# Will this change to a Trainium2 kernel pass its check?

The kernel runs 3 model parts in a row (granite350, mixerl, yuan) on the 8 cores of one Trainium2 chip. It is written with Tile and Bass and kept as a source tree under src/, which a build step joins into one file. The check builds it, runs it in the instruction-level simulator with the race detector on, and compares the outputs with a reference. The source before the change passes.

## The change

~~~diff
--- a/src/granite350/front.py
+++ b/src/granite350/front.py
@@ -55,7 +55,7 @@
     for h in range(2):
         S.pe.wait(S.dve, flipped[h])
         done = accumulate(S, nc, ar.bank(2)[:, 0:256], [(m.hT[:, i, :], w[:, i, :]) for i in range(4 * h, 4 * h + 4)], first=h == 0, last=h == 1)
-    warm.keep(S, nc, k, 5, 14)
+    warm.keep(S, nc, k, 5, 22)
     S.dve.wait(S.pe, done)
     S.dve.wait(S.pool, r1)
     a, b = m.rope_a[:, 0:256], m.rope_b[:, 0:256]
--- a/src/granite350/mlp.py
+++ b/src/granite350/mlp.py
@@ -103,7 +103,7 @@
 def output(S, nc, k, e):
     m, own = k.g, rows(e, True)
     k.y0_ready = []
-    for n, (line, eng) in enumerate(((S.dve, nc.vector), (S.pool, nc.gpsimd))):
+    for n, (line, eng) in enumerate(((S.dve, nc.vector), ((S.pool, nc.gpsimd), (S.dve, nc.vector))[e])):
         half = slice(512 * n, 512 * n + 512)
         k.y0_ready.append((line, line.settle(eng.tensor_tensor(m.y0[own, half], m.got[own, half], m.x1[own, half], op=ALU.add))))
         S.leave(line, m.y0, m.got, m.x1)
--- a/src/granite350/order.py
+++ b/src/granite350/order.py
@@ -19,7 +19,8 @@
         query.run(S, nc, k)
     for out, src in ((g.kall, g.kr), (g.vall, g.v)):
         ex.send(out[:], src[:], **rows_to_all)
-    k.stream.batch("w_o1", gains[1], rows, *own, "w_down1", sent=(g.kr, g.v))
+    k.stream.batch("w_q1", sent=(g.kr,))
+    k.stream.batch("w_o1", gains[1], rows, *own, "w_down1", sent=(g.v,))
     with k.beats.section("granite_own") as S:
         attention.run(S, nc, k)
         mixout.run(S, nc, k)
--- a/src/mixerl/channels.py
+++ b/src/mixerl/channels.py
@@ -3,29 +3,30 @@
 from src.common.types import ACT, BF, F32
 from src.mixerl import config as C
 from src.yuan import fold as yuan_fold
-NORM_BANKS = (4, 5, 4)
+NORM_BANKS = (6, 7, 6)
 def factors(S, nc, k):
     m, c = k.m, k.consts
     for j in range(C.TILES):
         last = nc.vector.bn_aggr(m.small[:, 16 * j : 16 * j + 2], m.x2full[:, :, 384 + 12 * j : 396 + 12 * j].bitcast(F32))
     came = S.dve.mark(last)
     S.pe.wait(S.dve, came)
-    warm.keep(S, nc, k, 7, 12)
+    warm.keep(S, nc, k, 5, 12)
     S.pool.wait(S.dve, came)
     var = m.small[:, 0 : 16 * C.TILES].rearrange("p (j s) -> p j s", s=16)[:, :, 1]
     S.dve.wait(S.pool, norms.rsqrt(S, nc, var, var, 1.0, C.EPS, c.half[:].broadcast_to((128, C.TILES))))
-def norm(S, nc, k, tiles):
-    m, c, ar = k.m, k.consts, k.arena
-    for j in tiles:
-        src = m.x2full[:, :, 128 * j : 128 * j + 128]
-        h = S.dve.mark(norms.apply(nc, m.hj[j][:].rearrange("p (c f) -> p c f", c=8), src, m.small[:, 16 * j : 16 * j + 2]))
-        S.pe.wait(S.dve, h)
-        out = ar.bank(NORM_BANKS[j]).bitcast(BF)
-        cols = m.hj[j][:].rearrange("p (q i) -> p i q", i=8)
-        t = transpose.blocks(S, nc, c.ident, [out[:, 128 * i : 128 * i + 128] for i in range(8)], [cols[:, i, :] for i in range(8)])
-        line, copy = ((S.act, nc.scalar.copy), (S.dve, nc.vector.tensor_copy))[j > 0]
-        line.wait(S.pe, t)
-        k.hT_ready[j] = (line, line.mark(copy(m.hT[:, :, 128 * j : 128 * j + 128], out.rearrange("p (i t) -> p i t", i=8))))
+def apply(S, nc, k, j):
+    m = k.m
+    src = m.x2full[:, :, 128 * j : 128 * j + 128]
+    return S.dve.mark(norms.apply(nc, m.hj[j][:].rearrange("p (c f) -> p c f", c=8), src, m.small[:, 16 * j : 16 * j + 2]))
+def turn(S, nc, k, j, normed):
+    m, c = k.m, k.consts
+    S.pe.wait(S.dve, normed)
+    out = k.arena.bank(NORM_BANKS[j]).bitcast(BF)
+    cols = m.hj[j][:].rearrange("p (q i) -> p i q", i=8)
+    t = transpose.blocks(S, nc, c.ident, [out[:, 128 * i : 128 * i + 128] for i in range(8)], [cols[:, i, :] for i in range(8)])
+    line, copy = ((S.act, nc.scalar.copy), (S.dve, nc.vector.tensor_copy))[j > 0]
+    line.wait(S.pe, t)
+    k.hT_ready[j] = (line, line.mark(copy(m.hT[:, :, 128 * j : 128 * j + 128], out.rearrange("p (i t) -> p i t", i=8))))
 def up(S, nc, k, group):
     m, ar = k.m, k.arena
     w = k.stream.tiles["m_up"]
@@ -57,24 +58,26 @@
     k.hT_ready = {}
     scaled = yuan_fold.scale(S, nc, k, 3)
     factors(S, nc, k)
-    norm(S, nc, k, C.FIRST)
+    for j in C.FIRST:
+        turn(S, nc, k, j, apply(S, nc, k, j))
+    normed = apply(S, nc, k, 2)
     S.dve.wait(S.act, scaled)
     yuan_fold.add(S, nc, k, 3)
     up(S, nc, k, C.FIRST)
+    turn(S, nc, k, 2, normed)
     for j in C.FIRST:
         down(S, nc, k, j)
     k.gelu_done = []
-    S.leave(S.pe, m.hT, c.ident, c.zeros, k.stream.tiles["m_up"], *ar.pairs[0:2], *m.hj[0:2])
+    S.leave(S.pe, m.hT, c.ident, c.zeros, k.stream.tiles["m_up"], *ar.pairs[0:2], *m.hj)
     S.leave(S.act, m.hT, m.gc, m.b_up, *ar.pairs[0:2])
-    S.leave(S.dve, m.x2full, m.hT, m.small, *ar.pairs[0:2], *m.hj[0:2])
+    S.leave(S.dve, m.x2full, m.hT, m.small, *ar.pairs[0:2], *m.hj)
     S.leave(S.pool, m.small, c.half)
 def last(S, nc, k):
-    m, c, ar = k.m, k.consts, k.arena
-    norm(S, nc, k, C.LAST)
+    m, ar = k.m, k.arena
+    k.hT_ready = {j: (S.act, 0) for j in C.LAST}
     up(S, nc, k, C.LAST)
     k.gelu_done = []
     nc.scalar.preload_act_table(ACT.Silu)
-    S.leave(S.pe, m.hT, m.gc, c.ident, k.stream.tiles["m_up"], *ar.pairs[0:3], m.hj[2])
+    S.leave(S.pe, m.hT, m.gc, k.stream.tiles["m_up"], *ar.pairs[0:2])
     S.leave(S.act, m.gc, m.b_up, *ar.pairs[0:2])
-    S.leave(S.dve, m.x2full, m.hT, m.small, m.hj[2], ar.pairs[2])
 
--- a/src/mixerl/order.py
+++ b/src/mixerl/order.py
@@ -25,8 +25,10 @@
     with section("granite_late_down") as S:
         mlp.late_down(S, nc, k)
     yuan_fold.section(k, 2, 3)
+    with section("yuan_pad") as S:
+        yuan_hidden.pad_weights(S, nc, k)
     ex.pair(g.got[mlp.rows(mlp.LATE, True), :], g.part[mlp.rows(mlp.LATE, False), :])
-    warm.waiting(k, 6, 12)
+    warm.waiting(k, 5, 12)
     k.stream.batch("y_in6", sent=(m.x2b,))
     with section("mixer_channels") as S:
         channels.first(S, nc, k)
@@ -35,19 +37,17 @@
     k.stream.batch("y_in7", sent=m.part[0:2])
     with section("mixer_last") as S:
         channels.last(S, nc, k)
-    yuan_fold.section(k, 4, 5)
-    warm.waiting(k, 7, 8)
+    with section("granite_late_output") as S:
+        mlp.output(S, nc, k, mlp.LATE)
     with section("mixer_output") as S:
         output.first(S, nc, k)
     ex.gather_rows(m.y1[0], m.y1o[0])
-    with section("yuan_pad") as S:
-        yuan_hidden.pad_weights(S, nc, k)
     k.stream.batch("y_down2", sent=m.y1o[0:1])
     with section("mixer_down2") as S:
         channels.down(S, nc, k, 2)
     ex.scatter(m.got[2], m.part[2])
-    yuan_fold.section(k, 5, 8)
-    with section("granite_late_output") as S:
-        mlp.output(S, nc, k, mlp.LATE)
-    warm.waiting(k, 7, 20)
+    with section("yuan_fold7") as S:
+        yuan_fold.on_pool(S, nc, k, 7)
+    yuan_fold.section(k, 4, 7)
+    warm.waiting(k, 7, 16)
 
--- a/src/yuan/fold.py
+++ b/src/yuan/fold.py
@@ -15,6 +15,12 @@
     w, first, second = _halves(k, i)
     S.dve.mark(nc.vector.scalar_tensor_tensor(first, first, k.g_y[:, i : i + 1], second, op0=ALU.mult, op1=ALU.add))
     S.leave(S.dve, w, k.consts.cols)
+def on_pool(S, nc, k, i):
+    w, first, second = _halves(k, i)
+    S.pool.settle(nc.gpsimd.tensor_scalar(second, second, k.g_y[:, 8 + i : 9 + i], None, op0=ALU.mult))
+    S.pool.settle(nc.gpsimd.tensor_scalar(first, first, k.g_y[:, i : i + 1], None, op0=ALU.mult))
+    S.pool.mark(nc.gpsimd.tensor_tensor(first, first, second, op=ALU.add))
+    S.leave(S.pool, w, k.consts.cols)
 def section(k, a, b, scaled=False):
     with k.beats.section(f"yuan_fold{a}") as S:
         for i in range(a, b):
--- a/src/yuan/plan.py
+++ b/src/yuan/plan.py
@@ -37,5 +37,5 @@
         for q in range(2):
             a, n = C.HID[2 * i + q]
             parts.append((w["w_down"][a : a + n, :], lambda t, q=q, n=n: t[0:n, q, :]))
-        stream.add(f"y_down{i}", [128, 2, C.DIM], parts, slot=(11, 12, 10)[i])
+        stream.add(f"y_down{i}", [128, 2, C.DIM], parts, slot=(11, 10, 12)[i])
 
~~~

## Review

The change touches src/granite350, src/mixerl and src/yuan, with the orders of the first two. Which files make up src/, so that the places of memory, streams and warm-up banks can be found?

~~~text
$ wc -l src/*
    1 src/NAME
  206 src/build.py
   41 src/common/arena.py
   50 src/common/consts.py
   42 src/common/exchange.py
    5 src/common/matmul.py
   22 src/common/norms.py
    7 src/common/reduce.py
   38 src/common/section.py
   34 src/common/stream.py
    4 src/common/transpose.py
    5 src/common/types.py
   11 src/common/warm.py
   52 src/granite350/attention.py
    7 src/granite350/config.py
   70 src/granite350/front.py
   24 src/granite350/keys.py
   64 src/granite350/mixout.py
  109 src/granite350/mlp.py
   38 src/granite350/order.py
   67 src/granite350/plan.py
   56 src/granite350/probs.py
   52 src/granite350/query.py
   13 src/granite350/rope.py
   28 src/granite350/scores.py
   11 src/main.py
   79 src/mixerl/channels.py
    5 src/mixerl/config.py
   20 src/mixerl/fold.py
   10 src/mixerl/hand.py
   52 src/mixerl/order.py
   17 src/mixerl/output.py
   39 src/mixerl/plan.py
   35 src/mixerl/tokens.py
   19 src/results.py
   12 src/schedule.py
   46 src/setup.py
    5 src/yuan/config.py
   21 src/yuan/fold.py
   73 src/yuan/hidden.py
   34 src/yuan/norm.py
   24 src/yuan/order.py
    8 src/yuan/output.py
   40 src/yuan/plan.py
 1596 total
~~~

The list shows 1596 lines over small files, with src/common holding the shared machinery. Which lines make up the Section helper in src/common/section.py?

~~~text
$ grep -rnE . src/common/section.py
1:class Line:
2:    def __init__(self, eng, sem):
3:        self.eng, self.sem, self.n, self.met = eng, sem, 0, {}
4:    def mark(self, inst):
5:        inst.then_inc(self.sem, 1)
6:        self.n += 1
7:        return self.n
8:    def settle(self, inst):
9:        self.wait(self, self.mark(inst))
10:        return self.n
11:    def wait(self, line, n):
12:        if n > self.met.get(line, 0):
13:            self.eng.wait_ge(line.sem, n)
14:            self.met[line] = n
15:class Section:
16:    def __init__(self, tc, sems, name):
17:        self.tc, self.name, self.done = tc, name, {}
18:        nc = tc.nc
19:        self.pe, self.act, self.dve, self.pool = (Line(e, s) for e, s in zip((nc.tensor, nc.scalar, nc.vector, nc.gpsimd), sems))
20:    def __enter__(self):
21:        self.body = self.tc.tile_critical(name=self.name, done=self.done)
22:        self.body.__enter__()
23:        return self
24:    def __exit__(self, *exc):
25:        for line in (self.pe, self.act, self.dve, self.pool):
26:            if line.n:
27:                self.done.setdefault((line.sem, line.n), [])
28:        return self.body.__exit__(*exc)
29:    def leave(self, line, *tensors):
30:        if line.n:
31:            self.done.setdefault((line.sem, line.n), []).extend(t[:] for t in tensors)
32:class Beats:
33:    def __init__(self, tc):
34:        self.tc, self.k = tc, 0
35:        self.sets = [[tc.alloc_semaphore(f"{e}{i}") for e in ("pe", "act", "dve", "pool")] for i in range(2)]
36:    def section(self, name):
37:        self.k += 1
38:        return Section(self.tc, self.sets[self.k % 2], name)
~~~

The section lines show two alternating sets of four semaphores. How does src/common/stream.py place weights into slots, and on which semaphores do its batches run?

~~~text
$ cat -n src/common/stream.py | sed -n '1,34p'
1	from src.common.arena import SLOT, SLOTS
2	from src.common.types import BF
3	RINGS = 16
4	class Stream:
5	    def __init__(self, arena, tc):
6	        self.tc, self.nc, self.arena, self.n, self.batches = tc, tc.nc, arena, 0, 0
7	        self.sems = [tc.alloc_semaphore(f"ring{i}") for i in range(RINGS)]
8	        self.plan, self.tiles = [], {}
9	    def add(self, name, shape, parts, slot=None):
10	        self.plan.append((name, shape, parts, len(self.plan) % SLOTS if slot is None else slot))
11	    def batch(self, *items, sent=()):
12	        self.batches += 1
13	        done = {}
14	        with self.tc.tile_critical(name=f"stream{self.batches}", done=done):
15	            if sent:
16	                self.nc.sync.clobber_nop([self.nc.sync.lower_ap(b[:]) for b in sent])
17	            for item in items:
18	                for eng, tile, sem, copies in self._upto(item) if isinstance(item, str) else [item]:
19	                    for out, src in copies:
20	                        eng.dma_start(out=out, in_=src).then_inc(sem, 16)
21	                    done.setdefault((sem, 16 * len(copies)), []).extend([tile[:], *(b[:] for b in sent)])
22	                    sent = ()
23	    def place(self, n):
24	        name, shape, parts, slot = self.plan[n]
25	        if name not in self.tiles:
26	            self.tiles[name] = self.arena.place(name, shape, BF, SLOT * slot)
27	        return self.tiles[name]
28	    def _upto(self, last):
29	        name = None
30	        while name != last:
31	            name, shape, parts, slot = self.plan[self.n]
32	            tile = self.place(self.n)
33	            yield self.nc.sync, tile, self.sems[self.n % RINGS], [(part(tile), src) for src, part in parts]
34	            self.n += 1
~~~

stream.py shows sixteen ring semaphores chosen by plan index, with sent tiles named by a nop on sync. What does src/common/arena.py give as slot size and bank layout?

~~~text
$ cat -n src/common/arena.py | sed -n '1,41p'
1	from src.common.types import F32, U8
2	SLOT, SLOTS = 8192, 13
3	RING, CONST, RECV, WORK = 0, 106496, 110592, 163328
4	END = 212832
5	CELLS = dict(
6	    x=2048, y0=2048, hT=2048, rope_a=4096, rope_b=4096, kr=512, v=512, qr=2048, vx=4160, kT=8192, qT=4096, p=4096,
7	    mixT=2048, mixN=2048, small=512, small2=512, xs=2080, xo=2080, part=2048,
8	)
9	class Arena:
10	    def __init__(self, nc, stack):
11	        self.nc = nc
12	        self.base = -(-nc.sbuf_base // 32) * 32
13	        stack.enter_context(nc.sbuf_tensor("arena", [128, END], U8))
14	        at, self.cells = WORK, {}
15	        for name, size in CELLS.items():
16	            self.cells[name] = (at, at + size)
17	            at += size
18	        assert at <= END, at
19	        self.pairs = [nc.alloc_psum_tensor(f"pair{i}", [128, 1024], F32) for i in range(4)]
20	    def place(self, name, shape, dtype, offset):
21	        return self.nc.alloc_sbuf_tensor_at(name, list(shape), dtype, offset=self.base + offset)
22	    def cell(self, cell, name, shape, dtype, at=0, wide=False):
23	        a, b = self.cells[cell]
24	        size = 4 if dtype == F32 else 2
25	        for d in shape[1:]:
26	            size *= d
27	        assert wide or a + at + size <= b, (name, at, size)
28	        return self.place(name, shape, dtype, a + at)
29	    def bank(self, i):
30	        return self.pairs[i // 2][:, 512 * (i % 2) : 512 * (i % 2) + 512]
31	class Region:
32	    def __init__(self, arena, start, end):
33	        self.arena, self.at, self.end = arena, start, end
34	    def __call__(self, name, shape, dtype, size):
35	        n = size
36	        for d in shape[1:]:
37	            n *= d
38	        t = self.arena.place(name, shape, dtype, self.at)
39	        self.at += -(-n // 32) * 32
40	        assert self.at <= self.end, (name, self.at, self.end)
41	        return t
~~~

Slots are 8192 bytes in a ring of 13, and bank i lies in pair i // 2, so banks 6 and 7 are pair 3. What banks and memory do factors, norm, up, down, first and last of src/mixerl/channels.py use, and which accesses does each leave?

~~~text
$ cat -n src/mixerl/channels.py | sed -n '1,79p'
1	from src.common import norms, transpose, warm
2	from src.common.matmul import accumulate
3	from src.common.types import ACT, BF, F32
4	from src.mixerl import config as C
5	from src.yuan import fold as yuan_fold
6	NORM_BANKS = (4, 5, 4)
7	def factors(S, nc, k):
8	    m, c = k.m, k.consts
9	    for j in range(C.TILES):
10	        last = nc.vector.bn_aggr(m.small[:, 16 * j : 16 * j + 2], m.x2full[:, :, 384 + 12 * j : 396 + 12 * j].bitcast(F32))
11	    came = S.dve.mark(last)
12	    S.pe.wait(S.dve, came)
13	    warm.keep(S, nc, k, 7, 12)
14	    S.pool.wait(S.dve, came)
15	    var = m.small[:, 0 : 16 * C.TILES].rearrange("p (j s) -> p j s", s=16)[:, :, 1]
16	    S.dve.wait(S.pool, norms.rsqrt(S, nc, var, var, 1.0, C.EPS, c.half[:].broadcast_to((128, C.TILES))))
17	def norm(S, nc, k, tiles):
18	    m, c, ar = k.m, k.consts, k.arena
19	    for j in tiles:
20	        src = m.x2full[:, :, 128 * j : 128 * j + 128]
21	        h = S.dve.mark(norms.apply(nc, m.hj[j][:].rearrange("p (c f) -> p c f", c=8), src, m.small[:, 16 * j : 16 * j + 2]))
22	        S.pe.wait(S.dve, h)
23	        out = ar.bank(NORM_BANKS[j]).bitcast(BF)
24	        cols = m.hj[j][:].rearrange("p (q i) -> p i q", i=8)
25	        t = transpose.blocks(S, nc, c.ident, [out[:, 128 * i : 128 * i + 128] for i in range(8)], [cols[:, i, :] for i in range(8)])
26	        line, copy = ((S.act, nc.scalar.copy), (S.dve, nc.vector.tensor_copy))[j > 0]
27	        line.wait(S.pe, t)
28	        k.hT_ready[j] = (line, line.mark(copy(m.hT[:, :, 128 * j : 128 * j + 128], out.rearrange("p (i t) -> p i t", i=8))))
29	def up(S, nc, k, group):
30	    m, ar = k.m, k.arena
31	    w = k.stream.tiles["m_up"]
32	    for j in group:
33	        S.pe.wait(*k.hT_ready[j])
34	    cols = slice(128 * group[0], 128 * group[-1] + 128)
35	    k.gelu_done = []
36	    for n in range(4):
37	        out = ar.bank(n)[:, 0 : 128 * len(group)]
38	        t = accumulate(S, nc, out, [(w[:, i, 128 * n : 128 * n + 128], m.hT[:, i, cols]) for i in range(8)])
39	        S.act.wait(S.pe, t)
40	        k.gelu_done.append(S.act.mark(nc.scalar.activation(m.gc[:, n, cols], out, ACT.Gelu_apprx_tanh, bias=m.b_up[:, n : n + 1])))
41	def down(S, nc, k, j):
42	    m, ar = k.m, k.arena
43	    w = k.stream.tiles["m_down"]
44	    for mark in k.gelu_done:
45	        S.pe.wait(S.act, mark)
46	    for n in range(2):
47	        out = ar.bank(4 + 2 * (j % 2) + n)
48	        t = accumulate(S, nc, out, [(m.gc[:, q, 128 * j : 128 * j + 128], w[:, q, 512 * n : 512 * n + 512]) for q in range(4)])
49	        line, copy = ((S.act, nc.scalar.copy), (S.dve, nc.vector.tensor_copy))[n]
50	        line.wait(S.pe, t)
51	        line.mark(copy(m.part[j][:, 4 * n : 4 * n + 4, :], out.rearrange("p (c f) -> p c f", c=4)))
52	    S.leave(S.pe, m.gc, w, ar.pairs[2 + j % 2])
53	    S.leave(S.act, m.part[j], ar.pairs[2 + j % 2])
54	    S.leave(S.dve, m.part[j], ar.pairs[2 + j % 2])
55	def first(S, nc, k):
56	    m, c, ar = k.m, k.consts, k.arena
57	    k.hT_ready = {}
58	    scaled = yuan_fold.scale(S, nc, k, 3)
59	    factors(S, nc, k)
60	    norm(S, nc, k, C.FIRST)
61	    S.dve.wait(S.act, scaled)
62	    yuan_fold.add(S, nc, k, 3)
63	    up(S, nc, k, C.FIRST)
64	    for j in C.FIRST:
65	        down(S, nc, k, j)
66	    k.gelu_done = []
67	    S.leave(S.pe, m.hT, c.ident, c.zeros, k.stream.tiles["m_up"], *ar.pairs[0:2], *m.hj[0:2])
68	    S.leave(S.act, m.hT, m.gc, m.b_up, *ar.pairs[0:2])
69	    S.leave(S.dve, m.x2full, m.hT, m.small, *ar.pairs[0:2], *m.hj[0:2])
70	    S.leave(S.pool, m.small, c.half)
71	def last(S, nc, k):
72	    m, c, ar = k.m, k.consts, k.arena
73	    norm(S, nc, k, C.LAST)
74	    up(S, nc, k, C.LAST)
75	    k.gelu_done = []
76	    nc.scalar.preload_act_table(ACT.Silu)
77	    S.leave(S.pe, m.hT, m.gc, c.ident, k.stream.tiles["m_up"], *ar.pairs[0:3], m.hj[2])
78	    S.leave(S.act, m.gc, m.b_up, *ar.pairs[0:2])
79	    S.leave(S.dve, m.x2full, m.hT, m.small, m.hj[2], ar.pairs[2])
~~~

The channels lines raise a first hazard: turn for tile 2 leaves a DVE copy out of bank 6, and down for tile 1 writes bank 4 + 2 * 1 + 0 = 6 with its printed PE waits on gelu_done alone. Does accumulate in src/common/matmul.py add a wait that decides this?

~~~text
$ grep -rnE . src/common/matmul.py
1:def accumulate(S, nc, out, pairs, first=True, last=True):
2:    n = len(pairs)
3:    for i, (lhsT, rhs) in enumerate(pairs):
4:        inst = nc.tensor.matmul(out, lhsT=lhsT, rhs=rhs, start=first and i == 0, stop=last and i == n - 1)
5:    return S.pe.mark(inst)
~~~

accumulate adds no wait, and the PE waits in channels.py stand at lines 12, 22, 33 and 45. A second hazard is the stream: the change adds a batch up to w_q1 and exchanges slots 10 and 12 of y_down1 and y_down2. It needs the entries that come first in the stream plan. Which granite entries, w_q1 among them, does src/granite350/plan.py add and in which order?

~~~text
$ cat -n src/granite350/plan.py | sed -n '1,67p'
1	from types import SimpleNamespace
2	from src.common.arena import RECV
3	from src.common.types import BF, F32
4	ORDER = "(h p k) -> p h k"
5	def tensors(ar):
6	    def at(cell, name, shape, dtype=BF, at=0):
7	        return ar.cell(cell, "g_" + name, shape, dtype, at)
8	    return SimpleNamespace(
9	        x=at("x", "x", [128, 1024]),
10	        y0=at("y0", "y0", [128, 1024]),
11	        hT=at("hT", "hT", [128, 8, 128]),
12	        rope_a=at("rope_a", "rope_a", [128, 1024], F32),
13	        rope_b=at("rope_b", "rope_b", [128, 1024], F32),
14	        kr=at("kr", "kr", [128, 256]),
15	        v=at("v", "v", [128, 256]),
16	        qr=at("qr", "qr", [128, 1024]),
17	        vx=at("vx", "vx", [128, 8, 4, 65]),
18	        kT=at("kT", "kT", [128, 4, 8, 128]),
19	        kTp=ar.place("g_kTp", [128, 4, 6, 128], BF, RECV + 36928),
20	        qT=at("qT", "qT", [128, 4, 8, 4, 16]),
21	        p=[at("p", f"p{i}", [128, 512], at=1024 * i) for i in range(4)],
22	        mixT=at("mixT", "mixT", [128, 2, 4, 128]),
23	        mixN=at("mixN", "mixN", [128, 2, 4, 2, 64]),
24	        small=at("small", "small", [128, 64], F32),
25	        mrow=at("small", "mrow", [128, 16], at=256),
26	        junk0=at("mixT", "junk0", [128, 1024]),
27	        x1=at("rope_a", "x1", [128, 1024], F32),
28	        hidT=at("rope_b", "hidT", [128, 4, 4, 128]),
29	        x1b=at("qr", "x1b", [128, 1024]),
30	        xs=[at(cell, f"xs{e}", [128, 8, 64]) for e, cell in enumerate(("xo", "part"))],
31	        xr=[ar.place(f"g_xr{e}", [128, 8, 64], BF, RECV + 28736 + 1024 * e) for e in range(2)],
32	        xT=[at("hT", "xT0", [128, 8, 128]), at("qT", "xT1", [128, 8, 128], at=2048)],
33	        got=ar.place("g_got", [128, 1024], BF, RECV),
34	        fr=ar.place("g_fr", [128, 1], F32, RECV + 30784),
35	        fo=at("small2", "fo", [128, 1], F32, 448),
36	        sg=[at("p", f"sg{i}", [128, 512], F32, 2048 * i) for i in range(2)],
37	        hid=[at("mixN", f"hid{i}", [128, 512], at=1024 * i) for i in range(2)],
38	        junk=at("qT", "junk", [128, 1024]),
39	        part=at("xs", "part", [128, 1024]),
40	        kall=ar.place("g_kall", [128, 8, 256], BF, RECV),
41	        vall=ar.place("g_vall", [128, 8, 256], BF, RECV + 4096),
42	    )
43	def tile(x, t):
44	    return x.rearrange("p (h c k) -> p h k c", h=2, k=4)[:, t // 4, t % 4, :]
45	def loads(stream, w):
46	    def rows(name, h, cols=slice(0, 1024)):
47	        return w[name].rearrange("(h p k) n -> p h k n", h=2, k=4)[:, h, :, cols]
48	    def narrow(name):
49	        part = (w[name].rearrange("(h p k) n -> p h (k n)", h=2, k=4), lambda t: t[:].rearrange("p (h k) n -> p h (k n)", h=2))
50	        stream.add(name, [128, 8, 256], [part])
51	    def queries(n):
52	        parts = [(rows("w_q", h, slice(512 * n, 512 * n + 512)), lambda t, h=h: t[:, 4 * h : 4 * h + 4, :]) for h in range(2)]
53	        stream.add(f"w_q{n}", [128, 8, 512], parts)
54	    narrow("w_k")
55	    queries(0)
56	    narrow("w_v")
57	    queries(1)
58	    wo = w["w_o"].rearrange("(kp kv g e) n -> kp kv e g n", kp=2, kv=2, g=4)
59	    for kp in range(2):
60	        stream.add(f"w_o{kp}", [128, 4, 1024], [(wo[kp, kv], lambda t, kv=kv: t[64 * kv : 64 * kv + 64]) for kv in range(2)])
61	    for name in ("w_gate", "w_up"):
62	        for h in range(2):
63	            stream.add(f"{name}{h}", [128, 4, 1024], [(rows(name, h), lambda t: t[:])])
64	def loads_down(stream, w):
65	    down = w["w_down"].rearrange("(f p k) n -> f p k n", f=2, k=4)
66	    for f in range(2):
67	        stream.add(f"w_down{f}", [128, 4, 1024], [(down[f], lambda t: t[:])])
~~~

Stream entries without an explicit slot take index modulo 13, while the y_down entries name slots. In which order does src/setup.py join the plan files?

~~~text
$ cat -n src/setup.py | sed -n '1,46p'
1	from types import SimpleNamespace
2	from src.common.arena import CONST, RECV, Arena, Region
3	from src.common.consts import Consts
4	from src.common.exchange import Exchange
5	from src.common.section import Beats
6	from src.common.stream import Stream
7	from src.common.types import BF
8	from src.granite350 import config as granite_config
9	from src.granite350 import plan as granite_plan
10	from src.mixerl import plan as mixer_plan
11	from src.yuan import plan as yuan_plan
12	def build(tc, ins, stack):
13	    nc = tc.nc
14	    k = SimpleNamespace(nc=nc)
15	    k.arena = ar = Arena(nc, stack)
16	    k.w = {n.removeprefix("granite350_"): v for n, v in ins.items() if n.startswith("granite350_")}
17	    mw = {n.removeprefix("mixerl_"): v for n, v in ins.items() if n.startswith("mixerl_")}
18	    yw = {n.removeprefix("yuan_"): v for n, v in ins.items() if n.startswith("yuan_")}
19	    k.g, k.m, k.y = granite_plan.tensors(ar), mixer_plan.tensors(ar), yuan_plan.tensors(ar)
20	    region = Region(ar, CONST, RECV)
21	    k.consts = c = Consts(region, granite_config.BIG)
22	    k.cos, k.sin = region("cos", [128, 32], BF, 2), region("sin", [128, 32], BF, 2)
23	    k.g_t, k.b_t, k.b_dn = (region(n, [128, 128], BF, 2) for n in ("g_t", "b_t", "b_dn"))
24	    k.b_c16 = region("b_c16", [128, 8], BF, 2)
25	    k.rows = {"g_t": (k.g_t, mw["g_t0"]), "b_t": (k.b_t, mw["b_t0"]), "b_dn": (k.b_dn, mw["b_c0down"])}
26	    k.g_a, k.g_m = (c.gain(k.w[n], granite_plan.ORDER) for n in ("g_a", "g_m"))
27	    k.g_c, k.b_c = (c.gain(mw[n], "(p k) -> p k") for n in ("g_c0", "b_c0"))
28	    k.b_tu, k.b_td, k.b_up, k.g_y = (c.turned(v) for v in (mw["b_tu0"], mw["b_td0"], mw["b_c0up"], yw["g_m"]))
29	    k.ss1, k.r1, k.ss2, k.r2 = (k.g.small[:, i : i + 1] for i in range(4))
30	    k.stream = Stream(ar, tc)
31	    granite_plan.loads(k.stream, k.w)
32	    mixer_plan.loads(k.stream, mw, "m_up")
33	    granite_plan.loads_down(k.stream, k.w)
34	    yuan_plan.loads_in(k.stream, yw, range(0, 2))
35	    mixer_plan.loads(k.stream, mw, "m_tok")
36	    yuan_plan.loads_in(k.stream, yw, range(2, 4))
37	    mixer_plan.loads(k.stream, mw, "m_down")
38	    yuan_plan.loads_in(k.stream, yw, range(4, 8))
39	    yuan_plan.loads_down(k.stream, yw)
40	    k.beats = Beats(tc)
41	    k.sems = {n: tc.alloc_semaphore(f"in_{n}") for n in ("x", "cos", "sin", "gains", "late", "rows", *k.rows)}
42	    g, m, y = k.g, k.m, k.y
43	    buffers = [g.kall, g.vall, *g.xr, g.fr, g.got, m.xt, m.ht, m.x2full, *m.got, *m.y1, *y.got, y.y0, *y.y2]
44	    stack.enter_context(tc.manual_schedule())
45	    k.ex = Exchange(tc, stack, buffers, 26)
46	    return k
~~~

The plan puts m_up at index 10 and w_down1 at index 12, so slot order is a hazard that Tile must track. The sections hand Tile a done table of semaphore counts and tensors, and the bank 6 hazard depends on whether Tile adds waits inside a critical section. Which pages of docs describe the critical section and the race detector?

~~~text
$ grep -rnE 'tile_critical|race detector|manual_schedule|semaphore race|vector clock' docs
(library or docs, not printed)
~~~

docs pointed to docs/trainium-docs/programming-models/02-tile.md line 118 for a raw body with no waits added between its own instructions, and to 02-psum.md line 206 for bank conflicts. Does Tile add waits inside a critical section?

~~~text
$ cat -n docs/trainium-docs/programming-models/02-tile.md | sed -n '116,195p'
(library or docs, not printed)
~~~

Does the page say that a PE write and a DVE read of one bank without a semaphore count as a conflict?

~~~text
$ cat -n docs/trainium-docs/memories/02-psum.md | sed -n '184,212p'
(library or docs, not printed)
~~~

02-tile.md line 118 has Tile add no waits between the instructions of a body, and by 02-psum.md line 206 the detector reports unordered accesses by two engines, here PE and DVE, to one bank and quadrant. The stream hazard depends on which section reads w_q1 and the weights whose slots the down weights take. Which lines of src read stream tiles by name?

~~~text
$ grep -rnE 'stream\.(tiles|place|batch)|w_q' src
src/granite350/query.py:12:    w_q, w_v = (k.stream.tiles[n] for n in ("w_q0", "w_v"))
src/granite350/query.py:16:        S.dve.wait(S.pe, accumulate(S, nc, ar.bank(3 + kv)[:, 0:256], [(m.hT[:, i, :], w_q[:, i, cols]) for i in range(8)]))
src/granite350/query.py:25:    S.leave(S.pe, m.hT, m.qr, c.ident, c.zeros, *ar.pairs, w_q, w_v)
src/granite350/query.py:35:    wq = k.stream.tiles[f"w_q{n}"]
src/granite350/mlp.py:22:        w = k.stream.tiles[f"{name}{h}"]
src/granite350/mlp.py:28:    S.leave(S.pe, x, *[k.stream.tiles[f"{name}{h}"] for h in range(2)], k.arena.pairs[BANKS[name][0] // 2])
src/granite350/mlp.py:55:        w = k.stream.tiles[f"w_down{f}"]
src/granite350/mlp.py:83:    S.leave(S.pe, m.hidT, *m.hid, k.consts.ident, *[k.stream.tiles[f"w_down{h}"] for h in range(2)], *ar.pairs)
src/granite350/mlp.py:100:    S.leave(S.pe, m.hidT, *[k.stream.tiles[f"w_down{h}"] for h in range(2)], ar.pairs[3])
src/granite350/order.py:13:    k.stream.batch(gains[0], x, "w_k", cos, sin, "w_v")
src/granite350/order.py:22:    k.stream.batch("w_o1", gains[1], rows, *own, "w_down1", sent=(g.kr, g.v))
src/granite350/order.py:28:    k.stream.batch("y_in3", sent=(*g.xs, g.fo))
src/granite350/front.py:53:    w = k.stream.tiles["w_k"]
src/granite350/mixout.py:17:        wo = k.stream.tiles[f"w_o{kp}"]
src/granite350/mixout.py:21:    S.leave(S.pe, *[k.stream.tiles[f"w_o{n}"] for n in range(2)])
src/granite350/plan.py:52:        parts = [(rows("w_q", h, slice(512 * n, 512 * n + 512)), lambda t, h=h: t[:, 4 * h : 4 * h + 4, :]) for h in range(2)]
src/granite350/plan.py:53:        stream.add(f"w_q{n}", [128, 8, 512], parts)
src/granite350/attention.py:27:    S.leave(S.pe, m.hT, k.stream.tiles["w_q1"], m.kall, m.kT, m.kTp, m.qT, m.mrow, m.vx, m.qr, m.mixN, c.ident, c.zeros, *m.p)
src/mixerl/tokens.py:8:    w = k.stream.tiles["m_tok"]
src/mixerl/order.py:20:    k.stream.batch("m_down", sent=(m.hn, g.y0))
src/mixerl/order.py:30:    k.stream.batch("y_in6", sent=(m.x2b,))
src/mixerl/order.py:35:    k.stream.batch("y_in7", sent=m.part[0:2])
src/mixerl/order.py:45:    k.stream.batch("y_down2", sent=m.y1o[0:1])
src/mixerl/channels.py:31:    w = k.stream.tiles["m_up"]
src/mixerl/channels.py:43:    w = k.stream.tiles["m_down"]
src/mixerl/channels.py:67:    S.leave(S.pe, m.hT, c.ident, c.zeros, k.stream.tiles["m_up"], *ar.pairs[0:2], *m.hj[0:2])
src/mixerl/channels.py:77:    S.leave(S.pe, m.hT, m.gc, c.ident, k.stream.tiles["m_up"], *ar.pairs[0:3], m.hj[2])
src/mixerl/fold.py:3:    w = k.stream.tiles["m_up"]
src/mixerl/fold.py:16:    w = k.stream.tiles["m_up"]
src/yuan/fold.py:7:    w = k.stream.tiles[f"y_in{i}"]
src/yuan/hidden.py:10:    w = [k.stream.tiles[f"y_in{i}"] for i in range(8)]
src/yuan/hidden.py:52:            w = k.stream.tiles[f"y_down{b // 2}"]
src/yuan/hidden.py:60:    S.leave(S.pe, m.hid, *[k.stream.tiles[f"y_down{i}"] for i in range(3)], pair)
src/yuan/hidden.py:64:    w = k.stream.place(len(k.stream.plan) - 1)
~~~

The decisive pair stays the DVE copy of turn for tile 2 and the PE write of down for tile 1, both in bank 6. Does the check of the changed kernel report that pair?

## Verdict

1. The change moves tile 2's transposes into mixer_channels, between up and the two down calls, with NORM_BANKS (6, 7, 6).
2. Before, norm for tile 2 ran in mixer_last in bank 4 (channels.py 73), and Tile ordered it across sections by the left pairs. Tiles 0 and 1 copied out of banks 4 and 5, and up waits for both hT_ready marks (33) before down.
3. Now the transposes of tile 2 into bank 6 follow up's wait for tile 0's copy, so that write is safe. DVE then copies bank 6 into hT. down for tile 1 writes bank 4 + 2 * 1 + 0 = 6 (47), but its PE waits are gelu_done on ACT (44-45), made before turn. accumulate adds none, and hT_ready[2] is not waited for.
4. Tile adds no waits between the instructions of a critical body (02-tile.md 118), and 02-psum.md 206 makes unordered accesses by two engines to one bank and quadrant a conflict. This should fire: PE write against DVE read.
5. Others: w_q1 is plan entry 3, read in attention (27), and its early batch follows both sends; y_down1 and y_down2 take m_up's and w_down1's slots, whose readers leave them (channels 77, mlp 100); on_pool settles both products; the late output settles both DVE halves. A build refusal over Pool operand forms is not fully ruled out. Result: data race.

Forecast: data race.

## The check

~~~text
tile_stack_granite350_mixerl_yuan.py: 42 modules, 1443 lines
E   concourse.bass_interp.WorkerRaceCondition: Worker process crashed during simulation: 1 (exit code 1), 2 (exit code 1), 3 (exit code 1), 4 (exit code 1), 5 (exit code 1), 6 (exit code 1), 7 (exit code 1), 8 (exit code 1)
E   Worker 1 raised bass_rust.PsumBankConflict: PSUM bank conflict (core 0): PE WRITE(pair3) and the earlier DVE READ(pair3) both use PSUM bank 6, partitions 0-31, and nothing orders them: the earlier instruction is DVE instruction #121 and engine PE is only synchronized with DVE instructions through #119. Two engines may not access one 2048-byte PSUM bank within the same 32-partition quadrant at the same time, reads included and whether or not their bytes overlap (here partitions 0-127 on DVE and 0-127 on PE): the bank is one single-ported RAM per partition and the hardware does not arbitrate. On trn2 the NEFF runs to completion and NRT reports TRAINIUM_NC_ERROR_TYPE_PSUM_COLLISION (NRT_EXEC_COMPLETED_WITH_ERR, code 1004), a colliding read can return corrupted data and a colliding Activation or DVE write is mostly dropped; measured for every pairing of a PE write, an Activation read or write and a DVE read or write in one block, clean across quadrants and across banks. Order the two with a semaphore wait, or put them on different banks. (neuron-cc's scheduler fences such pairs, in a
E   Prior Instruction I-2182 : DVE TensorCopy wait:S[pe1]>=98 out=[dt.bfloat16@timed_kernel/m_hT_139_set+256:[[3072, 128], [384, 8], [1, 128]]] in=[dt.bfloat16@pair3_set:[[2048, 128], [1, 1024]]]  update:S[dve1]++1 layer=timed_kernel
E   Current Instruction I-2199 :  PE Matmult out=[dt.float32@pair3_set:[[1024, 128], [1, 512]]] in=[dt.bfloat16@timed_kernel/m_down_1796_set:[[4096, 128], [1, 512]], dt.bfloat16@timed_kernel/m_gc_140_set+128:[[1536, 128], [1, 128]]] start_tensor_calc=True stop_tensor_calc=False tile_size=(128, 128) tile_position=(0, 0)  layer=timed_kernel
E   Prior READ AP: PhysicalAccessPattern(ap=[[2048, 128], [1, 1024]], offset=0, dtype=dt.bfloat16, dynamic_ap_info=None, memref='pair3', memsetref='pair3_set', shape_register=None, bass_ap=None)
E   Current WRITE AP: PhysicalAccessPattern(ap=[[1024, 128], [1, 512]], offset=0, dtype=dt.float32, dynamic_ap_info=None, memref='pair3', memsetref='pair3_set', shape_register=None, bass_ap=None)
E   Prior Instruction Traceback:
E     File "test_sim_stack_granite350_mixerl_yuan.py", line 1161, in test_tile_stack_granite350_mixerl_yuan
E       _rtest()
E     File "test_sim_stack_granite350_mixerl_yuan.py", line 867, in test_tile_stack_granite350_mixerl_yuan
E       _ret = tile_stack_granite350_mixerl_yuan_kernel(tc, ins, outs)
E     File "src/main.py:11, in tile_stack_granite350_mixerl_yuan_kernel
E       schedule__run(tc, ins, outs)
E     File "src/schedule.py:10, in schedule__run
E       mixerl_order__run(k)
E     File "src/mixerl/order.py:34, in mixerl_order__run
E       mixerl_channels__first(S, nc, k)
E     File "src/mixerl/channels.py:67, in mixerl_channels__first
E       mixerl_channels__turn(S, nc, k, 2, normed)
E     File "src/mixerl/channels.py:29, in mixerl_channels__turn
E       k.hT_ready[j] = (line, line.mark(copy(m.hT[:, :, 128 * j : 128 * j + 128], out.rearrange("p (i t) -> p i t", i=8))))
E   Current Instruction Traceback:
E     File "test_sim_stack_granite350_mixerl_yuan.py", line 1161, in test_tile_stack_granite350_mixerl_yuan
E       _rtest()
E     File "test_sim_stack_granite350_mixerl_yuan.py", line 867, in test_tile_stack_granite350_mixerl_yuan
E       _ret = tile_stack_granite350_mixerl_yuan_kernel(tc, ins, outs)
E     File "src/main.py:11, in tile_stack_granite350_mixerl_yuan_kernel
E       schedule__run(tc, ins, outs)
E     File "src/schedule.py:10, in schedule__run
E       mixerl_order__run(k)
E     File "src/mixerl/order.py:34, in mixerl_order__run
E       mixerl_channels__first(S, nc, k)
E     File "src/mixerl/channels.py:69, in mixerl_channels__first
E       mixerl_channels__down(S, nc, k, j)
E     File "src/mixerl/channels.py:49, in mixerl_channels__down
E       t = common_matmul__accumulate(S, nc, out, [(m.gc[:, q, 128 * j : 128 * j + 128], w[:, q, 512 * n : 512 * n + 512]) for q in range(4)])
E     File "src/common/matmul.py:4, in common_matmul__accumulate
E       inst = nc.tensor.matmul(out, lhsT=lhsT, rhs=rhs, start=first and i == 0, stop=last and i == n - 1)
E   (The other workers' errors are in this exception's `raised`, and on stderr.)
1 failed
~~~

## Finding the cause

The output names the expected pair: DVE instruction #121, the copy of turn at channels.py line 29, against the down matmul in bank 6, with PE synchronized through #119. PE has to wait for that copy before down for tile 1. Does the check then pass, or show another unordered access?

PsumBankConflict names PE WRITE(pair3) and the earlier DVE READ(pair3) in bank 6, with PE ordered only through DVE instruction #119 and the copy being #121. NORM_BANKS = (6, 7, 6) and the call turn(S, nc, k, 2, normed) at channels.py line 67 put the transposes of tile 2 into bank 6, and line 29 copies them out on DVE, recording hT_ready[2]. The loop at line 69 then runs down for tile 1, whose first output is bank 4 + 2 * 1 + 0 = 6. In down, PE waits on the gelu_done marks of ACT alone, and accumulate adds no wait. Before the change that copy ran in mixer_last from bank 4, in a later section. Moving turn into first without a PE wait on hT_ready[2] set the race off.

~~~diff
--- a/src/mixerl/channels.py
+++ b/src/mixerl/channels.py
@@ -66,6 +66,8 @@
     up(S, nc, k, C.FIRST)
     turn(S, nc, k, 2, normed)
     for j in C.FIRST:
+        if j == 1:
+            S.pe.wait(*k.hT_ready[2])
         down(S, nc, k, j)
     k.gelu_done = []
     S.leave(S.pe, m.hT, c.ident, c.zeros, k.stream.tiles["m_up"], *ar.pairs[0:2], *m.hj)
~~~

The kernel likely passes. PE waits for the DVE mark of tile 2's copy before down for tile 1 writes bank 6. The copy depends on the earlier transposes, so no cycle arises. The other parts of the change likely hold.

~~~text
tile_stack_granite350_mixerl_yuan.py: 42 modules, 1445 lines
Relative error of output 0 in the simulator: 1.542e-03
Relative error of output 1 in the simulator: 3.785e-03
Relative error of output 2 in the simulator: 4.904e-03
1 passed
~~~

## Why

In src/mixerl/channels.py the change makes turn transpose tile 2 into PSUM bank 6, part of pair3, inside mixer_channels, and DVE copies that bank into m.hT. down for tile 1 then writes bank 4 + 2 * 1 + 0 = 6, while its PE waits cover the ACT marks in gelu_done and not hT_ready[2]. The first run raised PsumBankConflict: the copy was DVE instruction #121, and PE was synchronized through #119. The second run added just a PE wait on hT_ready[2] before down for tile 1 and passed, which isolates the missing wait.

To carry away: in mixer_channels, down's PE writes into banks that hT copies had read held where PE had first waited for those copies' hT_ready marks, and failed where that wait was missing for tile 2.

Read before the verdict: src/common/stream.py:1-34, src/common/arena.py:1-41, src/mixerl/channels.py:1-79, src/granite350/plan.py:1-67, src/setup.py:1-46, docs/trainium-docs/programming-models/02-tile.md:116-195, docs/trainium-docs/memories/02-psum.md:184-212.
